# Will this change to a Trainium2 kernel pass its check?

The kernel runs 4 model parts in a row (falcon, t5enc, olmo, t5dec) on the 8 cores of one Trainium2 chip. It is written with Tile and Bass and kept as a source tree under src/, which a build step joins into one file. The check builds it, runs it in the instruction-level simulator with the race detector on, and compares the outputs with a reference. The source before the change passes.

## The change

~~~diff
--- a/src/common/columns.py
+++ b/src/common/columns.py
@@ -1,5 +1,6 @@
 from src.common import norms
 from src.common.dims import ACT, ALU, BF, CORES, D, F32, GROUP, KT, P
+from src.common.exchange import LANES
 from src.common.proj import COLUMN, accumulate
 FLIGHT = 6.5
 def gather(k, spot, own, squares=None, skip=0):
@@ -10,7 +11,7 @@
         every = k.put("squares", [CORES, n], F32, skip=n * 4)
         outs.append(every[:])
     k.lanes[0] += 1
-    with k.tc.collective(replica_groups=GROUP, shared_outs=outs, sems=len(outs), stream=(k.channel, "columns", k.lanes[0] % 2)) as cc:
+    with k.tc.collective(replica_groups=GROUP, shared_outs=outs, sems=len(outs), stream=(k.channel, "columns", k.lanes[0] % LANES)) as cc:
         inc = cc.remote_dma_broadcast_einops(full[:], own.rearrange("p m t -> p (m t)"), remote_sem=cc.sems[0], repeat="R p f -> S p R f")
         if squares is not None:
             cc.remote_dma_broadcast_einops(every[:], squares, remote_sem=cc.sems[1], repeat="R p f -> S (R p) f")
@@ -22,7 +23,7 @@
     _, count, n = own.shape
     full = k.put(spot, [P, CORES, count * n], BF, skip)
     k.lanes[0] += 1
-    with k.tc.collective(replica_groups=GROUP, shared_outs=[full[:]], sems=1, stream=(k.channel, "columns", k.lanes[0] % 2)) as cc:
+    with k.tc.collective(replica_groups=GROUP, shared_outs=[full[:]], sems=1, stream=(k.channel, "columns", k.lanes[0] % LANES)) as cc:
         inc = cc.remote_dma_broadcast_einops(full[:], own.rearrange("p m t -> p (m t)"), remote_sem=cc.sems[0], repeat="R p f -> S p R f")
         cc.wait_inc(cc.sems[0], inc, acquire=[full[:]])
     return full[:].rearrange("p r (j t) -> p r j t", j=count)
--- a/src/common/exchange.py
+++ b/src/common/exchange.py
@@ -10,7 +10,7 @@
     ht = k.put(spot, [P, CORES, count * BLOCK], BF)
     gather(k, ht, hown, [(lo * BLOCK, min(lo + step, count) * BLOCK) for lo in range(0, count, step)])
     return ht
-LANES = 3
+LANES = 4
 def scatter_rows(k, dst, src):
     k.lanes[0] += 1
     with k.tc.collective(replica_groups=GROUP, shared_outs=[dst], sems=1, stream=(k.channel, k.lanes[0] % LANES)) as cc:
--- a/src/common/flip.py
+++ b/src/common/flip.py
@@ -3,7 +3,7 @@
     rows, size = part.rows, part.size
     hown = k.put("hown", [P, part.count, KT, SHARE], BF, skip=part.first * KT * SHARE * 2)
     source = xn[rows, :].rearrange("r (k p) -> r k p" if natural else "r (p k) -> r k p", k=KT)
-    banks = k.ring(k.banks[2:4])
+    banks = k.ring(k.banks[-2:])
     spread = lambda v, half: v[:, half * 8 : half * 8 + 8].unsqueeze(1).unsqueeze(3).to_broadcast([P, part.count, 8, SHARE])
     for half in range(2):
         flat = banks.next([P, 8, size], BF)
--- a/src/common/partial.py
+++ b/src/common/partial.py
@@ -39,8 +39,10 @@
             if len(self.arriving) > 1:
                 yield from self.adds(banks)
     def finish(self, banks):
+        wait = FLIGHT
         while self.arriving:
-            yield idle(FLIGHT, True)
+            yield idle(wait, True)
+            wait = 3.0
             for _, us, _ in self.adds(banks):
                 yield busy(us, True)
 
--- a/src/common/parts.py
+++ b/src/common/parts.py
@@ -20,6 +20,7 @@
         return [(s, min(2, self.last - s)) for s in range(self.first, self.last, 2)]
 ALL = Part(0, 8)
 FALCON_MAIN, FALCON_TAIL = Part(0, 6), Part(6, 8)
+NEXT_MAIN = FALCON_MAIN
 ENC_MAIN, ENC_TAIL = Part(4, 6), Part(0, 4)
 OLMO, DEC = Part(4, 6), Part(4, 5)
 
--- a/src/common/plan.py
+++ b/src/common/plan.py
@@ -28,8 +28,8 @@
     "yrow": _at((ROWS + 16 * KB, 4, "start o_out")),
     "kc": _all(CROSS, 4 * KB),
     "vc": _all(CROSS + 4 * KB, 4 * KB),
-    "ht": _at((HT, 32, "start f_attn"), (HT, 24, "f_out e_qkv"), (HT, 8, "e_out o_qkv")),
-    "ht2": _at((HT + 24 * KB, 8, "f_out e_in"), (HT + 8 * KB, 16, "e_out o_qkv")),
+    "ht": _at((HT, 24, "start e_attn"), (HT, 8, "e_out o_qkv")),
+    "ht2": _at((HT + 24 * KB, 8, "start e_in"), (HT + 8 * KB, 16, "e_out o_qkv")),
     "xt": _at((HT + 24 * KB, 8, "o_in o_mlp"), (HT + 24 * KB, 8, "d_in d_mlp")),
     "mixf": _at((HT, 8, "o_attn o_out"), (HT, 4, "d_self d_cross")),
     "yf": _at((HT + 8 * KB, 8, "o_out o_mlp"), (HT + 4 * KB, 4, "d_self d_mlp")),
@@ -47,7 +47,7 @@
     "qt": _heads(QKV, QKV + 9 * KB),
     "kt": _heads(QKV + 4 * KB, QKV + 10 * KB),
     "v": _heads(QKV + 8 * KB, QKV + 11 * KB),
-    "vt": _at((QKV + 12 * KB, 4, "f_qkv f_qkv"), (QKV + 12 * KB, 4, "e_qkv e_qkv")),
+    "vt": _at((QKV + 12 * KB, 4, "f_qkv f_out"), (QKV + 12 * KB, 4, "e_qkv e_qkv")),
     "hid": _at((QKV, 12, "f_mlp f_mlp"), (QKV, 4, "e_mlp e_mlp"), (QKV, 4, "o_mlp o_mlp"), (QKV, 4, "d_mlp d_mlp")),
     "hid2": _at((QKV + 12 * KB, 4, "f_mlp e_in"), (QKV + 4 * KB, 5, "e_mlp o_out")),
     "memt": _at((WORK, 16, "start f_qkv")),
@@ -83,6 +83,6 @@
     def __init__(self, scores, probs, mix, proj):
         self.scores, self.probs, self.mix, self.proj = scores, probs, mix, proj
 WIDE = AttentionBanks((0, 2), (4, 5), 6, (7,))
-def narrow(half):
-    return AttentionBanks(half[:1], half[2:3], half[3], half)
+TAIL_HIGH = AttentionBanks((4, 6), (2,), 3, HIGH)
+TAIL_LOW = AttentionBanks((0, 2), (4,), 5, LOW)
 
--- a/src/common/show.py
+++ b/src/common/show.py
@@ -4,7 +4,7 @@
 def steps(k, x, out, blocks, after=None):
     if after:
         yield until(lambda: after.done)
-    flips = k.ring(k.banks[2:4])
+    flips = k.ring(k.banks[-2:])
     for b in blocks:
         rows = k.put("orow", [P, D], BF)
         for half in range(2):
--- a/src/falcon/layer.py
+++ b/src/falcon/layer.py
@@ -1,13 +1,15 @@
-from src.common import norms, publish, residual, rows
+from src.common import flip, norms, publish, residual, rows
 from src.common.attention import Attention
-from src.common.chains import Side, fork, idle, join
+from src.common.chains import Side, busy, fork, idle, join
 from src.common.dims import BF, D, F32, P
+from src.common.exchange import BLOCK, gather_blocks
 from src.common.heads_out import HeadsOut
 from src.common.parts import ALL, FALCON_MAIN, FALCON_TAIL
-from src.common.plan import HIGH, LOW, WIDE, narrow
-from src.common.renew import normed
-from src.falcon import alibi, mlp, qkv
+from src.common.plan import HIGH, LOW, TAIL_HIGH, WIDE
+from src.common.renew import GATHER, NORM, normed
+from src.falcon import alibi, mlp
 from src.falcon import config as c
+from src.falcon.qkv import Qkv
 def inputs(k):
     x = rows.load_own(k, k.ins["falcon_x"])
     vecs = k.vectors.load("falcon", "g_a b_a b_q b_k b_v")
@@ -20,26 +22,27 @@
     k = k.at("f_in", HIGH, "main")
     yield fork(memory)
     yield idle(8.0)
-    ht = yield from normed(k, x, ALL, norms.layer_norm, c.EPS, vecs["g_a"], vecs["b_a"])
+    ht, ht2 = yield from all_normed(k, x, vecs)
     k.consts.more()
     k = k.at("f_qkv", LOW)
     gap = alibi.band(k)
     soon()
-    q, keys, v = yield from qkv.steps(k, ht, vecs)
+    qkv = Qkv(k, vecs)
+    yield from qkv.steps(k, ht, FALCON_MAIN)
     yield join(memory)
     k = k.at("f_attn", LOW)
     mixt, x1 = k.put("mixt", [P, 2, c.TOKENS], BF), k.put("x", [P, D], F32)
     bias = lambda i: lambda n, count: (k.consts.pick[32 * n : 32 * n + 2, i, 0:count], bias_rows[32 * n : 32 * n + 2, :])
     def attention(here, part, banks):
         out = HeadsOut(here, part, mixt, here.stream.use("falcon.w_o"), residual.add_to(here, x, x1), here.ring(banks.proj), bias(0))
-        return out, Attention(here, banks, c.HEAD, q, keys, v, lambda qb: qb + 1, lambda h, qb: alibi.of_block(gap, h, qb), 1.0, out.done)
+        return out, Attention(here, banks, c.HEAD, qkv.q, qkv.keys, qkv.v, lambda qb: qb + 1, lambda h, qb: alibi.of_block(gap, h, qb), 1.0, out.done)
     out, heads = attention(k, FALCON_MAIN, WIDE)
     yield from out.beside(heads.steps(FALCON_MAIN.blocks))
     y = k.shared["y0"] = k.put("yrow", [P, D], BF)
     adds = Side(tail_adds(k, Side(tail_mlp(k, x1, vecs, bias))))
-    before = Side(tail_attention(k, attention, adds))
+    before = Side(tail_attention(k, qkv, ht2, attention, adds))
     yield fork(before)
-    k = k.at("f_out", LOW)
+    k = k.at("f_out", LOW[:2])
     yield from out.rest(k.ring())
     ht = yield from normed(k, x1, FALCON_MAIN, norms.layer_norm, c.EPS, vecs["g_m"], vecs["b_m"])
     yield join(before)
@@ -48,9 +51,21 @@
     partial, banks = yield from mlp.steps(k, ht, FALCON_MAIN, "hid", vecs, residual.add_to(k, x1, y), bias(1), adds)
     yield from partial.finish(banks)
     return y, k.shared["tail mlp"]
-def tail_attention(k, attention, adds):
+def all_normed(k, x, vecs):
+    xn = k.put("xn", [P, D], BF)
+    norms.layer_norm(k, x, xn, ALL.rows, c.EPS)
+    yield idle(NORM, True)
+    hown = flip.rows_to_channels(k, xn, ALL, vecs["g_a"], vecs["b_a"])
+    yield busy(1.5)
+    split = FALCON_MAIN.count * BLOCK
+    ht = gather_blocks(k, "ht", hown[:, 0:split], FALCON_MAIN.count)
+    ht2 = gather_blocks(k, "ht2", hown[:, split:], FALCON_TAIL.count)
+    yield idle(GATHER)
+    return ht, ht2
+def tail_attention(k, qkv, ht, attention, adds):
     k = k.at("f_out", HIGH, "tail")
-    out, heads = attention(k, FALCON_TAIL, narrow(HIGH))
+    yield from qkv.steps(k, ht, FALCON_TAIL)
+    out, heads = attention(k, FALCON_TAIL, TAIL_HIGH)
     yield from heads.steps(FALCON_TAIL.blocks)
     yield from out.flush()
     k.shared["tail"] = out
--- a/src/falcon/qkv.py
+++ b/src/falcon/qkv.py
@@ -1,20 +1,21 @@
 from src.common import flip, proj
 from src.common.dims import ALU, BF, HEADS_DIM, P
-from src.common.parts import ALL
 from src.falcon import config as c
-def steps(k, ht, vecs):
-    q, keys, vt = (k.put(spot, [P, 2, c.TOKENS], BF) for spot in ("qt", "kt", "vt"))
-    v = k.put("v", [P, c.BLOCKS, HEADS_DIM], BF)
-    banks, flips = k.ring(k.banks[0:3]), k.ring(k.banks[3:4])
-    def biased(out, bias, scale, tokens):
-        def done(m, psum):
-            k.dve.tensor_scalar(out=out[:, m, tokens], in0=psum[:], scalar1=bias[:, m : m + 1], scalar2=scale, op0=ALU.add, op1=ALU.mult)
-        return done
-    for chunk in ALL.chunks(4):
-        tokens = ALL.tokens(chunk)
-        for name, out, scale in (("v", vt, 1.0), ("q", q, c.SCALE), ("k", keys, 1.0)):
-            w = k.stream.use("falcon.w_" + name)
-            yield from proj.transposed(k, w, range(2), ht, chunk, biased(out, vecs["b_" + name], scale, tokens), banks)
-        flip.columns_to_rows(k, vt, v, tokens, flips)
-    return q, keys, v
+class Qkv:
+    def __init__(self, k, vecs):
+        self.vecs = vecs
+        self.q, self.keys, self.vt = (k.put(spot, [P, 2, c.TOKENS], BF) for spot in ("qt", "kt", "vt"))
+        self.v = k.put("v", [P, c.BLOCKS, HEADS_DIM], BF)
+    def steps(self, k, ht, part):
+        banks, flips = k.ring(k.banks[:-1]), k.ring(k.banks[-1:])
+        def biased(out, bias, scale, tokens):
+            def done(m, psum):
+                k.dve.tensor_scalar(out=out[:, m, tokens], in0=psum[:], scalar1=bias[:, m : m + 1], scalar2=scale, op0=ALU.add, op1=ALU.mult)
+            return done
+        for chunk in part.chunks(4):
+            tokens = part.tokens(chunk)
+            for name, out, scale in (("v", self.vt, 1.0), ("q", self.q, c.SCALE), ("k", self.keys, 1.0)):
+                w = k.stream.use("falcon.w_" + name)
+                yield from proj.transposed(k, w, range(2), ht, chunk, biased(out, self.vecs["b_" + name], scale, tokens), banks)
+            flip.columns_to_rows(k, self.vt, self.v, tokens, flips)
 
--- a/src/olmo/layer.py
+++ b/src/olmo/layer.py
@@ -3,12 +3,13 @@
 from src.common.chains import Side, busy, fork, idle, join
 from src.common.dims import ACT, ALU, BF, F32, KT, P
 from src.common.parts import OLMO
-from src.common.plan import HIGH, LOW, narrow
+from src.common.plan import HIGH, LOW, AttentionBanks
 from src.common.renew import as_is
 from src.common.wide_glu import WideGlu
 from src.olmo import qkv
 from src.olmo import config as c
 from src.olmo.config import Columns
+MAIN_HIGH = AttentionBanks((4, 5), (6,), 7, ())
 def main(k, x, before, vecs, late):
     k = k.at("o_in", HIGH, "main")
     xt = yield from as_is(k, x, OLMO)
@@ -20,7 +21,7 @@
     mixt = k.put("mixt", [P, 2, c.TOKENS], BF)
     def done(qb, flat):
         k.copy(mixt[:, :, qb * P : (qb + 1) * P], flat[:])
-    heads = Attention(k, narrow(HIGH), c.HEAD, q, keys, v, lambda qb: qb + 1, lambda h, qb: k.consts.causal[:, (1 - qb) * P :], c.SCALE, done)
+    heads = Attention(k, MAIN_HIGH, c.HEAD, q, keys, v, lambda qb: qb + 1, lambda h, qb: k.consts.causal[:, (1 - qb) * P :], c.SCALE, done)
     yield from heads.steps(OLMO.blocks)
     mixed = columns.gather(k, "mixf", mixt[:])
     yield fork(Side(publish.steps(k, x, OLMO, k.outs[1], "y1_main"), True))
--- a/src/t5enc/layer.py
+++ b/src/t5enc/layer.py
@@ -4,11 +4,13 @@
 from src.common.dims import ACT, BF, D, F32, P
 from src.common.heads_out import HeadsOut
 from src.common.parts import ENC_MAIN, ENC_TAIL, FALCON_MAIN
-from src.common.plan import HIGH, LOW, narrow
+from src.common.plan import HIGH, LOW, TAIL_LOW, AttentionBanks
 from src.common.renew import normed
-from src.t5enc import bias, qkv
+from src.t5enc import bias
 from src.t5enc import config as c
+from src.t5enc.qkv import Qkv
 TILES = c.OWN_HIDDEN // P
+MAIN_HIGH = AttentionBanks((4, 0), (6, 2), 7, HIGH)
 def main(k, x, before, flat, vecs, late):
     k = k.at("e_in", HIGH, "main")
     ht = yield from normed(k, x, FALCON_MAIN, norms.rms_norm, c.EPS, vecs["g_a"])
@@ -16,22 +18,24 @@
     k = k.at("e_qkv", HIGH)
     yield fork(Side(publish.steps(k, x, FALCON_MAIN, k.outs[0], "y0_main"), True))
     band = bias.band(k, flat)
-    q, keys, v = yield from qkv.steps(k, ht)
+    qkv = Qkv(k)
+    yield from qkv.keys_and_values(k, ht)
     k = k.at("e_attn", HIGH)
     mixt, x1 = k.put("mixt", [P, 2, c.TOKENS], BF), k.put("x", [P, D], F32)
     def attention(here, part, banks):
         out = HeadsOut(here, part, mixt, here.stream.use("t5enc.w_o"), residual.add_to(here, x, x1), here.ring(banks.proj))
-        return out, Attention(here, banks, c.HEAD, q, keys, v, lambda qb: c.BLOCKS, lambda h, qb: bias.of_block(band, h, qb), 1.0, out.done)
-    out, heads = attention(k, ENC_MAIN, narrow(HIGH))
+        return out, Attention(here, banks, c.HEAD, qkv.q, qkv.keys, qkv.v, lambda qb: c.BLOCKS, lambda h, qb: bias.of_block(band, h, qb), 1.0, out.done)
+    out, heads = attention(k, ENC_MAIN, MAIN_HIGH)
     yield from heads.steps(ENC_MAIN.blocks)
     y = k.shared["y1"] = k.put("yrow", [P, D], BF)
     down = Side(tail_down(k))
     after = Side(tail_mlp(k, x1, vecs, down))
     adds = Side(tail_adds(k, after))
-    before = Side(tail_attention(k, attention, adds))
+    before = Side(tail_attention(k, qkv, ht, attention, adds))
     yield fork(before)
-    k = k.at("e_out", HIGH)
+    k = k.at("e_out", HIGH[2:])
     yield from out.rest(k.ring())
+    yield until(lambda: "tail queries" in k.shared)
     ht = yield from normed(k, x1, ENC_MAIN, norms.rms_norm, c.EPS, vecs["g_m"])
     yield join(before)
     k = k.at("e_mlp", HIGH)
@@ -44,9 +48,11 @@
     return y, (after, down)
 def mlp(k, ht, part, spot, x1, y):
     return glu.Glu(k, ACT.Gelu_apprx_tanh, TILES, ht, part, spot, residual.add_to(k, x1, y), glu.weights(k, "t5enc"))
-def tail_attention(k, attention, adds):
+def tail_attention(k, qkv, ht, attention, adds):
     k = k.at("e_out", LOW, "tail")
-    out, heads = attention(k, ENC_TAIL, narrow(LOW))
+    yield from qkv.project(k, "q", ht, (0, 4), k.ring())
+    k.shared["tail queries"] = True
+    out, heads = attention(k, ENC_TAIL, TAIL_LOW)
     yield from heads.steps(ENC_TAIL.blocks)
     yield from out.flush()
     k.shared["tail"] = out
--- a/src/t5enc/qkv.py
+++ b/src/t5enc/qkv.py
@@ -2,21 +2,22 @@
 from src.common.dims import ALU, BF, HEADS_DIM, P
 from src.common.parts import FALCON_MAIN
 from src.t5enc import config as c
-def steps(k, ht):
-    q, keys, vt = (k.put(spot, [P, 2, c.TOKENS], BF) for spot in ("qt", "kt", "vt"))
-    v = k.put("v", [P, c.BLOCKS, HEADS_DIM], BF)
-    banks, flips = k.ring(k.banks[0:3]), k.ring(k.banks[3:4])
-    def scaled(out, scale, tokens):
+class Qkv:
+    def __init__(self, k):
+        self.q, self.keys, self.vt = (k.put(spot, [P, 2, c.TOKENS], BF) for spot in ("qt", "kt", "vt"))
+        self.v = k.put("v", [P, c.BLOCKS, HEADS_DIM], BF)
+    def project(self, k, name, ht, chunk, banks):
+        out, scale, tokens = {"q": (self.q, c.SCALE), "k": (self.keys, 1.0), "v": (self.vt, 1.0)}[name] + (FALCON_MAIN.tokens(chunk),)
         def done(m, psum):
             if scale == 1.0:
                 k.copy(out[:, m, tokens], psum[:])
             else:
                 k.dve.tensor_scalar(out=out[:, m, tokens], in0=psum[:], scalar1=scale, scalar2=None, op0=ALU.mult)
-        return done
-    for chunk in FALCON_MAIN.chunks(4):
-        tokens = FALCON_MAIN.tokens(chunk)
-        for name, out, scale in (("v", vt, 1.0), ("q", q, c.SCALE), ("k", keys, 1.0)):
-            yield from proj.transposed(k, k.stream.use("t5enc.w_" + name), range(2), ht, chunk, scaled(out, scale, tokens), banks)
-        flip.columns_to_rows(k, vt, v, tokens, flips)
-    return q, keys, v
+        yield from proj.transposed(k, k.stream.use("t5enc.w_" + name), range(2), ht, chunk, done, banks)
+    def keys_and_values(self, k, ht):
+        banks, flips = k.ring(k.banks[:-1]), k.ring(k.banks[-1:])
+        for chunk in FALCON_MAIN.chunks(4):
+            for name in "vk" if chunk[0] == 0 else "vqk":
+                yield from self.project(k, name, ht, chunk, banks)
+            flip.columns_to_rows(k, self.vt, self.v, FALCON_MAIN.tokens(chunk), flips)
 
~~~

## Review

The change alters lanes, bank splits, and the plan spots ht, ht2 and vt. Which files does src/ hold, so that the plan and the weight stream can be opened?

~~~text
$ wc -l src/*
    1 src/NAME
  206 src/build.py
   31 src/common/arena.py
   63 src/common/attention.py
   52 src/common/chains.py
   68 src/common/columns.py
   35 src/common/consts.py
   14 src/common/dims.py
   18 src/common/exchange.py
   32 src/common/first.py
   32 src/common/flip.py
   28 src/common/glu.py
   33 src/common/heads_out.py
   33 src/common/kernel.py
    5 src/common/loads.py
   21 src/common/norms.py
   45 src/common/partial.py
   24 src/common/parts.py
   87 src/common/plan.py
   26 src/common/proj.py
   14 src/common/publish.py
   21 src/common/renew.py
    9 src/common/residual.py
   12 src/common/rows.py
    7 src/common/shards.py
   25 src/common/show.py
   22 src/common/softmax.py
   71 src/common/stream.py
   24 src/common/vectors.py
   39 src/common/wide_glu.py
   17 src/falcon/alibi.py
   17 src/falcon/config.py
   71 src/falcon/layer.py
   23 src/falcon/mlp.py
   19 src/falcon/qkv.py
    9 src/main.py
   28 src/olmo/config.py
   62 src/olmo/layer.py
   61 src/olmo/qkv.py
   48 src/schedule.py
   21 src/t5dec/config.py
   82 src/t5dec/layer.py
   40 src/t5dec/memory.py
   16 src/t5enc/bias.py
   18 src/t5enc/config.py
   70 src/t5enc/layer.py
   21 src/t5enc/qkv.py
 1721 total
~~~

The diff moves ht to "start e_attn" and ht2 to "start e_in" in src/common/plan.py. What are the offsets, the phase order and the other spots in the plan around these two?

~~~text
$ cat -n src/common/plan.py | sed -n '1,80p'
1	KB = 1024
2	STAGES = (
3	    "start f_in f_qkv f_attn f_out f_mlp e_in e_qkv e_attn e_out e_mlp "
4	    "o_in o_qkv o_attn o_out o_mlp d_in d_self d_cross d_mlp"
5	).split()
6	CONST, ROWS, CROSS, HT, QKV, WORK, Y, STREAM, TOP = (n * KB for n in (0, 6, 26, 34, 66, 82, 123, 147, 207))
7	def _all(offset, size):
8	    return [(offset, size, "start", "d_mlp")]
9	def _at(*places):
10	    return [(offset, int(size * KB), *when.split()) for offset, size, when in places]
11	def _attn(offset, size):
12	    return _at(*((offset, size, when) for when in ("f_attn f_out", "e_attn e_out", "o_attn o_attn", "d_self d_cross")))
13	def _heads(offset, small):
14	    return _at((offset, 4, "f_qkv f_out"), (offset, 4, "e_qkv e_out"), (small, 1, "o_qkv o_attn"), (small, 1, "d_self d_cross"))
15	SPOTS = {
16	    "ident": _all(CONST, 256),
17	    "sel": _all(CONST + 256, 2048),
18	    "pick": _all(CONST + 2304, 128),
19	    "ones": _all(CONST + 2432, 256),
20	    "causal": _all(CONST + 2688, 512),
21	    "eps": _all(CONST + 3200, 32),
22	    "vecs": _all(CONST + 3232, 992),
23	    "onesf": _all(CONST + 4224, 512),
24	    "stat": _all(CONST + 4736, 1408),
25	    "x": _at((ROWS, 8, "start o_out")),
26	    "xn": _at((ROWS + 8 * KB, 4, "start o_out")),
27	    "hown": _at((ROWS + 12 * KB, 4, "start o_out")),
28	    "yrow": _at((ROWS + 16 * KB, 4, "start o_out")),
29	    "kc": _all(CROSS, 4 * KB),
30	    "vc": _all(CROSS + 4 * KB, 4 * KB),
31	    "ht": _at((HT, 32, "start f_attn"), (HT, 24, "f_out e_qkv"), (HT, 8, "e_out o_qkv")),
32	    "ht2": _at((HT + 24 * KB, 8, "f_out e_in"), (HT + 8 * KB, 16, "e_out o_qkv")),
33	    "xt": _at((HT + 24 * KB, 8, "o_in o_mlp"), (HT + 24 * KB, 8, "d_in d_mlp")),
34	    "mixf": _at((HT, 8, "o_attn o_out"), (HT, 4, "d_self d_cross")),
35	    "yf": _at((HT + 8 * KB, 8, "o_out o_mlp"), (HT + 4 * KB, 4, "d_self d_mlp")),
36	    "x1t": _at((HT + 16 * KB, 8, "o_out d_in")),
37	    "hidf": _at((Y, 24, "o_mlp o_mlp"), (Y, 12, "d_mlp d_mlp")),
38	    "hidf2": _at((HT, 8, "o_mlp o_mlp")),
39	    "squared": _at((QKV + 9 * KB, 4, "o_out o_out"), (ROWS, 4, "o_mlp d_mlp")),
40	    "squares": _at((QKV + 13 * KB, 2, "o_out o_out"), (ROWS + 4 * KB, 2, "o_mlp d_mlp")),
41	    "scale": _at((QKV + 15 * KB, 1, "o_out o_out"), (ROWS + 6 * KB, 1, "o_mlp d_mlp")),
42	    "own": _at((QKV, 1, "o_out o_out"), (ROWS + 8 * KB, 1, "o_mlp d_mlp")),
43	    "own2": _at((ROWS + 9 * KB, 2, "d_in d_mlp")),
44	    "temp": _at((WORK + 24 * KB, 8, "o_out o_out"), (ROWS + 12 * KB, 4, "o_mlp d_in")),
45	    "orow": _at((ROWS + 16 * KB, 4, "d_in d_mlp")),
46	    "h": _at((HT + 8 * KB, 4, "d_in d_mlp")),
47	    "qt": _heads(QKV, QKV + 9 * KB),
48	    "kt": _heads(QKV + 4 * KB, QKV + 10 * KB),
49	    "v": _heads(QKV + 8 * KB, QKV + 11 * KB),
50	    "vt": _at((QKV + 12 * KB, 4, "f_qkv f_qkv"), (QKV + 12 * KB, 4, "e_qkv e_qkv")),
51	    "hid": _at((QKV, 12, "f_mlp f_mlp"), (QKV, 4, "e_mlp e_mlp"), (QKV, 4, "o_mlp o_mlp"), (QKV, 4, "d_mlp d_mlp")),
52	    "hid2": _at((QKV + 12 * KB, 4, "f_mlp e_in"), (QKV + 4 * KB, 5, "e_mlp o_out")),
53	    "memt": _at((WORK, 16, "start f_qkv")),
54	    "memt2": _at((Y, 16, "start f_qkv")),
55	    "mrow": _at((QKV, 16, "start f_in")),
56	    "s": _attn(WORK, 8),
57	    "p": _attn(WORK + 8 * KB, 4),
58	    "pt": _attn(WORK + 12 * KB, 4),
59	    "mix": _attn(WORK + 16 * KB, 1),
60	    "mixt": _at(*((WORK + 20 * KB, 4, when) for when in ("f_attn f_out", "e_attn e_out", "o_attn o_attn", "d_self d_cross"))),
61	    "band": _at((WORK + 24 * KB, 16, "start f_out"), (WORK + 24 * KB, 12, "e_qkv e_out")),
62	    "rope": _at((WORK + 24 * KB, 8, "o_in o_qkv")),
63	    "turned": _at((WORK + 32 * KB, 4, "o_qkv o_qkv")),
64	    "spin": _at((QKV + 12 * KB, 4, "o_qkv o_qkv")),
65	    "junk": _at((QKV, 1, "o_qkv o_qkv")),
66	    "brow": _at((WORK + 40 * KB, 1, "start e_in")),
67	    "gate": _at(*((WORK + 36 * KB, 4, when) for when in ("e_mlp o_out", "o_mlp d_mlp"))),
68	    "ysend": _at((Y + 16 * KB, 8, "start o_out")),
69	    "yrecv": _at((Y, 16, "f_attn o_out")),
70	    "stream": _all(STREAM, TOP - STREAM),
71	    "early": _at((WORK, 24, "f_mlp e_qkv"), (WORK, 24, "e_mlp o_qkv"), (WORK, 24, "o_out d_in")),
72	    "late": _at((WORK + 24 * KB, 8, "f_mlp e_in")),
73	}
74	def check():
75	    at = {s: i for i, s in enumerate(STAGES)}
76	    live = [(name, o, o + n, at[a], at[b]) for name, spots in SPOTS.items() for o, n, a, b in spots]
77	    for i, (name, lo, hi, a, b) in enumerate(live):
78	        assert lo % 32 == 0 and hi <= TOP and a <= b, name
79	        for other, lo2, hi2, a2, b2 in live[:i]:
80	            assert hi <= lo2 or hi2 <= lo or b < a2 or b2 < a, f"{name} and {other} share bytes"
~~~

The diff lets the t5enc tail project its queries on banks LOW from the 24 KB ht. What do the unchanged lines of this layer run beside that tail, and which ht or ht2 do they write?

~~~text
$ cat -n src/t5enc/layer.py | sed -n '1,70p'
1	from src.common import glu, norms, publish, residual
2	from src.common.attention import Attention
3	from src.common.chains import Side, fork, join, until
4	from src.common.dims import ACT, BF, D, F32, P
5	from src.common.heads_out import HeadsOut
6	from src.common.parts import ENC_MAIN, ENC_TAIL, FALCON_MAIN
7	from src.common.plan import HIGH, LOW, narrow
8	from src.common.renew import normed
9	from src.t5enc import bias, qkv
10	from src.t5enc import config as c
11	TILES = c.OWN_HIDDEN // P
12	def main(k, x, before, flat, vecs, late):
13	    k = k.at("e_in", HIGH, "main")
14	    ht = yield from normed(k, x, FALCON_MAIN, norms.rms_norm, c.EPS, vecs["g_a"])
15	    yield join(before)
16	    k = k.at("e_qkv", HIGH)
17	    yield fork(Side(publish.steps(k, x, FALCON_MAIN, k.outs[0], "y0_main"), True))
18	    band = bias.band(k, flat)
19	    q, keys, v = yield from qkv.steps(k, ht)
20	    k = k.at("e_attn", HIGH)
21	    mixt, x1 = k.put("mixt", [P, 2, c.TOKENS], BF), k.put("x", [P, D], F32)
22	    def attention(here, part, banks):
23	        out = HeadsOut(here, part, mixt, here.stream.use("t5enc.w_o"), residual.add_to(here, x, x1), here.ring(banks.proj))
24	        return out, Attention(here, banks, c.HEAD, q, keys, v, lambda qb: c.BLOCKS, lambda h, qb: bias.of_block(band, h, qb), 1.0, out.done)
25	    out, heads = attention(k, ENC_MAIN, narrow(HIGH))
26	    yield from heads.steps(ENC_MAIN.blocks)
27	    y = k.shared["y1"] = k.put("yrow", [P, D], BF)
28	    down = Side(tail_down(k))
29	    after = Side(tail_mlp(k, x1, vecs, down))
30	    adds = Side(tail_adds(k, after))
31	    before = Side(tail_attention(k, attention, adds))
32	    yield fork(before)
33	    k = k.at("e_out", HIGH)
34	    yield from out.rest(k.ring())
35	    ht = yield from normed(k, x1, ENC_MAIN, norms.rms_norm, c.EPS, vecs["g_m"])
36	    yield join(before)
37	    k = k.at("e_mlp", HIGH)
38	    late(k)
39	    main_mlp = mlp(k, ht, ENC_MAIN, "hid", x1, y)
40	    yield from main_mlp.up()
41	    yield join(adds)
42	    yield from main_mlp.down()
43	    yield from main_mlp.rows.finish(main_mlp.banks)
44	    return y, (after, down)
45	def mlp(k, ht, part, spot, x1, y):
46	    return glu.Glu(k, ACT.Gelu_apprx_tanh, TILES, ht, part, spot, residual.add_to(k, x1, y), glu.weights(k, "t5enc"))
47	def tail_attention(k, attention, adds):
48	    k = k.at("e_out", LOW, "tail")
49	    out, heads = attention(k, ENC_TAIL, narrow(LOW))
50	    yield from heads.steps(ENC_TAIL.blocks)
51	    yield from out.flush()
52	    k.shared["tail"] = out
53	    yield fork(adds)
54	def tail_adds(k, after):
55	    k = k.at("e_out", LOW, "tail")
56	    yield from k.shared["tail"].rest(k.ring())
57	    yield fork(after)
58	def tail_mlp(k, x1, vecs, down):
59	    k = k.at("e_out", LOW, "tail")
60	    ht = yield from normed(k, x1, ENC_TAIL, norms.rms_norm, c.EPS, vecs["g_m"], None, "ht2")
61	    k = k.at("e_mlp", LOW)
62	    yield until(lambda: k.stream.has("t5enc.w_down"))
63	    both = k.shared["tail mlp"] = mlp(k, ht, ENC_TAIL, "hid2", x1, k.shared["y1"])
64	    yield from both.up()
65	    yield fork(down)
66	def tail_down(k):
67	    mlp = k.shared["tail mlp"]
68	    yield from mlp.down()
69	    yield from mlp.rows.finish(mlp.banks)
70	    yield fork(Side(publish.steps(k.at("e_mlp", LOW, "publish"), k.shared["y1"], ENC_TAIL, k.outs[1], "y1_tail", lambda: "decoder" in k.shared), True))
~~~

The diff changes the bank tuples handed to Attention, whose scores, probs, mix and proj have fixed slots. How does Attention use each of them, and how long does each tile live?

~~~text
$ cat -n src/common/attention.py | sed -n '1,63p'
1	from src.common.chains import busy
2	from src.common.dims import ALU, BANK, BF, F32, HEADS_DIM, P
3	from src.common.softmax import Softmax
4	class Attention:
5	    def __init__(self, k, banks, e, q, keys, v, key_blocks, band, scale, done):
6	        self.k, self.e, self.q, self.keys, self.v, self.key_blocks, self.band, self.scale, self.done = k, e, q, keys, v, key_blocks, band, scale, done
7	        self.soft, self.heads = Softmax(k), HEADS_DIM // e
8	        self.scores, self.flips, self.mix_bank = k.ring(banks.scores), k.ring(banks.probs), banks.mix
9	        self.pts, self.mixes, self.inverses = k.slots("pt", 2048, 2), k.slots("mix", 512, 2), k.slots("stat", 32, 4, 640)
10	        self.shifts, self.probs, self.ready, self.total, self.out, self.mixed = {}, {}, {}, {}, {}, []
11	    def steps(self, blocks):
12	        work = [(qb, h) for qb in blocks for h in range(self.heads)]
13	        for i in range(len(work) + 3):
14	            if i < len(work):
15	                self._score(*work[i])
16	            if 0 < i <= len(work):
17	                self._weigh(*work[i - 1])
18	            while self.mixed:
19	                self._hand_on(self.mixed.pop())
20	            if 1 < i <= len(work) + 1:
21	                self._flip(*work[i - 2])
22	            if i > 2:
23	                self._mix(*work[i - 3])
24	            yield busy(0.2 + 0.19 * self.key_blocks(work[min(i, len(work) - 1)][0]))
25	        self._hand_on(self.mixed.pop())
26	    def _score(self, qb, h):
27	        k, e, n = self.k, self.e, self.key_blocks(qb)
28	        m, row, keys = h * e // P, h * e % P, n * P
29	        s = self.scores.next([P, keys], F32)
30	        for lo in range(0, keys, BANK):
31	            hi = min(lo + BANK, keys)
32	            k.pe.matmul(s[:, lo:hi], lhsT=self.q[row : row + e, m, qb * P : (qb + 1) * P], rhs=self.keys[row : row + e, m, lo:hi], start=True, stop=True)
33	        if h == 0:
34	            self.total[qb] = self.soft.sums(self.heads)
35	        self.shifts[qb, h] = self.soft.shifted(s, keys, self.band(h, qb), self.scale) if self.band else self.soft.plain(s, keys)
36	    def _weigh(self, qb, h):
37	        self.probs[qb, h] = self.soft.exponentials(*self.shifts.pop((qb, h)), self.total[qb][:, h : h + 1])
38	    def _flip(self, qb, h):
39	        k, p, n = self.k, self.probs.pop((qb, h)), self.key_blocks(qb)
40	        flat, pt = self.flips.next([P, n, P], BF), self.pts.next([P, n, P], BF)
41	        for j in range(n):
42	            k.pe.transpose(out=flat[:, j, :], in_=p[:, j * P : (j + 1) * P], identity=k.consts.ident[:])
43	        k.copy(pt[:], flat[:])
44	        self.ready[qb, h] = pt
45	    def _mix(self, qb, h):
46	        k, e, pt, n = self.k, self.e, self.ready.pop((qb, h)), self.key_blocks(qb)
47	        if h == 0:
48	            self.out[qb] = k.arena.bank(self.mix_bank, [P, HEADS_DIM], F32)
49	        out = self.out[qb]
50	        for j in range(n):
51	            k.pe.matmul(out[:, h * e : (h + 1) * e], lhsT=pt[:, j, :], rhs=self.v[:, j, h * e : (h + 1) * e], start=j == 0, stop=j == n - 1)
52	        if h == self.heads - 1:
53	            inverse, mix = self.inverses.next([P, self.heads], F32), self.mixes.next([P, HEADS_DIM], BF)
54	            k.dve.reciprocal(inverse[:], self.total[qb][:])
55	            weigh = inverse[:].unsqueeze(2).to_broadcast([P, self.heads, e])
56	            k.dve.tensor_tensor(out=mix[:].rearrange("p (h e) -> p h e", e=e), in0=out[:].rearrange("p (h e) -> p h e", e=e), in1=weigh, op=ALU.mult)
57	            self.mixed.append((qb, mix))
58	    def _hand_on(self, mixed):
59	        k, (qb, mix) = self.k, mixed
60	        flat = self.flips.next([P, 2, P], BF)
61	        for m in range(2):
62	            k.pe.transpose(out=flat[:, m, :], in_=mix[:, m * P : (m + 1) * P], identity=k.consts.ident[:])
63	        self.done(qb, flat)
~~~

The layers call stream.use for weights, and the tails now also project queries with them. How does the stream place and load a weight?

~~~text
$ cat -n src/common/stream.py | sed -n '1,71p'
1	from src.common import plan
2	from src.common.arena import size_of
3	from src.common.dims import BF, P
4	from src.common.loads import SHORT, burst
5	UNIT = 8 * plan.KB
6	SEMS = 12
7	class Weight:
8	    def __init__(self, cut, per_unit, tiles):
9	        self.cut, self.per_unit, self.tiles = cut, per_unit, tiles
10	    def part(self, kt, lo, hi):
11	        if self.cut == "tiles":
12	            return self.tiles[kt // self.per_unit][:, kt % self.per_unit, lo:hi]
13	        unit = lo // self.per_unit
14	        return self.tiles[unit][:, kt, lo - unit * self.per_unit : hi - unit * self.per_unit]
15	class Stream:
16	    def __init__(self, k, queue):
17	        self.k, self.queue = k, queue
18	        self.room = plan.SPOTS["stream"][0][1]
19	        self.head, self.weights, self.turn = 0, {}, 0
20	        self.sems = [k.tc.alloc_semaphore(f"stream{i}") for i in range(SEMS)]
21	    def send(self, k, loads):
22	        skips = {}
23	        for key, source, cut, spot in loads:
24	            if spot == "rewind":
25	                self.head, spot = 0, "stream"
26	            if len(source.shape) == 4:
27	                self.weights[key] = self._unit(k, source, spot, skips)
28	                continue
29	            _, k_tiles, n = source.shape
30	            count, size = (k_tiles, n) if cut == "tiles" else (n, k_tiles)
31	            per_unit = min(count, UNIT // (size * size_of(BF)))
32	            tiles = []
33	            for lo in range(0, count, per_unit):
34	                hi = min(lo + per_unit, count)
35	                view = source[:, lo:hi, :] if cut == "tiles" else source[:, :, lo:hi]
36	                place = spot(lo // per_unit) if callable(spot) else spot
37	                tiles.append(self._unit(k, view, place, skips))
38	            self.weights[key] = Weight(cut, per_unit, tiles)
39	    def _unit(self, k, source, spot, skips):
40	        shape = list(source.shape)
41	        size = size_of(BF)
42	        for n in shape[1:]:
43	            size *= n
44	        if spot == "stream":
45	            if self.head + size > self.room:
46	                self.head = 0
47	            skip, self.head = self.head, self.head + size
48	        else:
49	            skip = skips.get(spot, 0)
50	            skips[spot] = skip + size
51	        tile = k.put(spot, shape, BF, skip)
52	        if len(shape) == 4:
53	            moves = [(tile[:, :, j, :], source[:, :, j, :]) for j in range(shape[2])]
54	        elif source.ap[1][0] == shape[2] or shape[2] * size_of(BF) <= SHORT:
55	            moves = [(tile[:], source)]
56	        else:
57	            moves = [(tile[:, j, :], source[:, j, :]) for j in range(shape[1])]
58	        self.load(tile, moves)
59	        return tile
60	    def load(self, tile, moves):
61	        sem = self.sems[self.turn % SEMS]
62	        self.turn += 1
63	        burst(self.k, self.queue, sem, [tile], moves)
64	    def has(self, key):
65	        return key in self.weights
66	    def use(self, key):
67	        return self.weights[key]
68	def by_channel(w):
69	    return w[:, :].rearrange("(p k) n -> p k n", p=P)
70	def by_row(w):
71	    return w[:, :].rearrange("(k p) n -> p k n", p=P)
~~~

How does schedule.py start the layers, and which engines does it keep in order?

~~~text
$ cat -n src/schedule.py | sed -n '1,48p'
1	from concourse import mybir
2	from src.common.chains import Driver, Side
3	from src.common.consts import Consts
4	from src.common.dims import BF, HEADS_DIM, P
5	from src.common.kernel import Kernel
6	from src.common.vectors import Vectors
7	from src.falcon import config as falcon_config
8	from src.falcon import layer as falcon
9	from src.olmo import config as olmo_config
10	from src.olmo import layer as olmo
11	from src.t5dec import config as t5dec_config
12	from src.t5dec import layer as t5dec
13	from src.t5dec import memory
14	from src.t5enc import bias
15	from src.t5enc import config as t5enc_config
16	from src.t5enc import layer as t5enc
17	ORDERED = {mybir.EngineType.PE, mybir.EngineType.Activation, mybir.EngineType.DVE, mybir.EngineType.Pool}
18	def run(tc, ins, outs):
19	    with tc.sbuf_pool(name="arena", bufs=1) as sbuf, tc.psum_pool(name="banks", bufs=1) as psum, tc.manual_schedule(engines=ORDERED):
20	        driver = Driver()
21	        driver.run(program(Kernel(tc, ins, outs, sbuf, psum)))
22	def program(k):
23	    ins = k.ins
24	    send = lambda here, prefix, loads: k.stream.send(here, [(f"{prefix}.{key}", *rest) for key, *rest in loads])
25	    k.consts, k.vectors = Consts(k), Vectors(k)
26	    k.sends, k.receives = k.slots("ysend", 4096, 2), k.at("f_attn").slots("yrecv", 8192, 2)
27	    k.shared.update(kc=k.put("kc", [P, 2, t5dec_config.MEMORY], BF), vc=k.put("vc", [P, memory.BLOCKS, HEADS_DIM], BF))
28	    own = falcon.inputs(k.at("f_in"))
29	    slots = k.slots("mrow", 4096, 4)
30	    first = memory.rows_in(k, range(4), slots)
31	    send(k, "t5dec", t5dec_config.memory_loads(ins))
32	    others = memory.rows_in(k, range(4, memory.BLOCKS), slots)
33	    send(k, "falcon", falcon_config.loads(ins))
34	    load = k.vectors.load
35	    enc_vecs, olmo_vecs, dec_vecs = load("t5enc", "g_a g_m"), load("olmo", "g_a2 g_m2"), load("t5dec", "g_a g_c g_m", True)
36	    flat = bias.skewed(k)
37	    def soon():
38	        k.vectors.start(k.pool)
39	        bias.skew(k, flat)
40	    def in_falcon(here):
41	        send(here, "falcon", falcon_config.late_loads(ins))
42	        send(here, "t5enc", t5enc_config.loads(ins))
43	    def in_t5enc(here):
44	        send(here, "olmo", olmo_config.loads(ins))
45	    y, tail = yield from falcon.main(k, *own, Side(memory.steps(k, first + others)), soon, in_falcon)
46	    y, tail = yield from t5enc.main(k, y, tail, flat, enc_vecs, in_t5enc)
47	    y, last = yield from olmo.main(k, y, tail, olmo_vecs, lambda here: send(here, "t5dec", t5dec_config.loads(ins)))
48	    yield from t5dec.main(k, y, last, dec_vecs)
~~~

The stream places each weight in "stream" or in a named spot such as "early", whose first life in the plan ends at e_qkv. Where does the t5enc config place w_q, now read in e_out, and how large is it?

~~~text
$ cat -n src/t5enc/config.py | sed -n '1,18p'
1	from src.common.dims import CORES, HEADS_DIM
2	from src.common.shards import spec
3	from src.common.stream import by_channel, by_row
4	TOKENS, BLOCKS, HEAD, HIDDEN = 768, 6, 64, 5120
5	HEADS = HEADS_DIM // HEAD
6	OWN_HIDDEN = HIDDEN // CORES
7	EPS = 1e-6
8	SCALE = 0.125
9	DISTANCES = 2 * TOKENS - 1
10	SHARDS = spec("t5enc", columns="w_q w_k w_v w_gate w_up", rows="w_o w_down pos_bias")
11	def loads(ins):
12	    w = lambda name: ins["t5enc_" + name]
13	    for name in ("w_q", "w_k", "w_v"):
14	        yield name, by_channel(w(name)), "tiles", "early"
15	    yield "w_o", by_row(w("w_o")), "tiles", "stream"
16	    yield "w_gate", by_channel(w("w_gate")), "tiles", "rewind"
17	    yield "w_up", by_channel(w("w_up")), "tiles", "stream"
18	    yield "w_down", by_row(w("w_down")), "tiles", "stream"
~~~

The t5enc config places w_q first in "early" at WORK, where "s" also lies from e_attn. Which docs lines say what a tile at a set offset does to an older tile still read later?

~~~text
$ grep -rnE 'offset=|overlap|deadlock|last (use|access|read)' docs
(library or docs, not printed)
~~~

Attention calls Softmax, and the plan spot "s" begins at WORK with 8 KB. Which spots, slots and sizes does softmax.py take during e_attn, so that the overlap with w_q can be settled?

~~~text
$ cat -n src/common/softmax.py | sed -n '1,22p'
1	from src.common.dims import ACT, ALU, BF, F32, P
2	from src.common.norms import FREE
3	HUGE = 3.0e38
4	class Softmax:
5	    def __init__(self, k):
6	        self.k = k
7	        self.scores, self.probs = k.slots("s", 4096, 2), k.slots("p", 2048, 2)
8	        self.low, self.total = k.slots("stat", 32, 8, 256), k.slots("stat", 32, 4, 512)
9	    def sums(self, heads):
10	        return self.total.next([P, heads], F32)
11	    def shifted(self, scores, keys, band, scale):
12	        s, low = self.scores.next([P, keys], F32), self.low.next([P, 1], F32)
13	        self.k.dve.tensor_tensor_reduce(out=s[:], in0=scores[:, 0:keys], in1=band, scale=-scale, scalar=HUGE, op0=ALU.add, op1=ALU.min, accum_out=low[:])
14	        return s[:], low, -1.0
15	    def plain(self, scores, keys):
16	        low = self.low.next([P, 1], F32)
17	        self.k.dve.reduce_max(out=low[:], in_=scores[:, 0:keys], axis=FREE, negate=True)
18	        return scores[:, 0:keys], low, 1.0
19	    def exponentials(self, s, low, sign, total):
20	        p = self.probs.next([P, s.shape[-1]], BF)
21	        self.k.act.activation(out=p[:], in_=s, func=ACT.Exp, bias=low[:], scale=sign, accum_out=total)
22	        return p
~~~

Softmax puts both "s" slots, 4096 bytes apart, at WORK, and w_q takes the first bytes of "early" at WORK. The search pointed to lines 48 to 65 of 02-tile.md. What becomes of a read of the older tile after the newer one is written?

~~~text
$ cat -n docs/trainium-docs/programming-models/02-tile.md | sed -n '44,72p'
(library or docs, not printed)
~~~

The page says a first write waits for the last use of older tiles on its bytes. The bytes overlap by plan line 71 and line 56; the size of w_q depends on dimension constants not yet read. What are D, HEADS_DIM, KT and SHARE, and do other lines use the early spot?

~~~text
$ grep -rnE '^(CORES|D|HEADS_DIM|KT|SHARE|P|BANK)\b|"early"|HEADS_DIM.*=|KT.*=.*P' src
src/common/dims.py:6:P = 128
src/common/dims.py:7:CORES = 8
src/common/dims.py:9:D = 2048
src/common/dims.py:10:KT = D // P
src/common/dims.py:11:SHARE = P // CORES
src/common/dims.py:12:HEADS_DIM = D // CORES
src/common/dims.py:13:BANK = 512
src/common/plan.py:71:    "early": _at((WORK, 24, "f_mlp e_qkv"), (WORK, 24, "e_mlp o_qkv"), (WORK, 24, "o_out d_in")),
src/common/vectors.py:13:        view = source[:].rearrange("(p k) -> p k", k=KT) if n == D and not natural else source[:].rearrange("(m p) -> p m", p=P)
src/common/show.py:19:    flat, mine = k.arena.bank(k.banks[2], [P, 2, P], BF), k.put("own", [P, HEADS_DIM], BF, skip=512)
src/t5dec/config.py:18:        yield name, by_row(w(name)), "tiles", "early"
src/t5dec/layer.py:60:        k.pe.matmul(out[:], lhsT=h[:, kt, :], rhs=w.part(kt, 0, HEADS_DIM), start=kt == 0, stop=kt == KT - 1)
src/olmo/config.py:14:        yield name, by_row(w(name)), "tiles", "early"
src/olmo/qkv.py:16:    raw, part = k.put("rope", [P, c.BLOCKS, 2, HEADS_DIM], F32, skip=2048), k.put("stat", [P, N], F32, skip=1152)
src/olmo/qkv.py:38:            rows = k.put("rope", [P, HEADS_DIM], BF, skip=6144 + 512 * (2 * b + i))
src/t5enc/config.py:14:        yield name, by_channel(w(name)), "tiles", "early"
~~~

HEADS_DIM is 256, so w_q is 16 x 256 x 2 = 8192 bytes. One question for the check is whether the late read of t5enc w_q closes a cycle of waits with the "s" tiles of e_attn.

## Verdict

1. The change moves the t5enc query projection of chunk (0, 4) from e_qkv to tail_attention in e_out. The plan changes ht and ht2 but leaves "early" alone.
2. t5enc/config.py lines 13-14 put w_q first in "early": WORK, 16 x 256 x 2 = 8192 bytes. Plan line 71 ends that spot at e_qkv. The attention "s" slots lie at WORK and WORK + 4096 (plan line 56, softmax.py line 7). Before, the last w_q read preceded the first score.
3. Now ENC_MAIN attention writes "s" on DVE (softmax.py line 13), and the tail matmuls read w_q afterwards. The Tile page makes that write wait for the last use of w_q. schedule.py line 17 keeps PE in program order: the tail matmul stands behind transposes of probabilities computed from "s". DVE waits for PE and PE for DVE: a cycle.
4. ht in t5enc: the wait on "tail queries" precedes the new normed call, so its 24 KB are read before reuse.
5. Open: the collective semaphores with LANES 4, banks 0 and 2 in e_attn beside other sides, and the shorter finish wait. None was worked through to the end. Step 3 weighs most, and the build likely refuses the kernel.

Forecast: deadlock.

## The check

~~~text
tile_stack_falcon_t5_olmo_t5dec_b.py: 45 modules, 1589 lines
E   concourse.bass_interp.DeadlockException: Deadlock detected!
E   Tile stream_424_2184 (needed by I-8131, InstRemoteWaitInc from src/common/loads.py:3) is waiting for a slot of tag 'offset=199680 bytes=8192 bufs=1 align_bytes=32' of pool 'arena' (bufs=1); all of that tag's slots are held by stream_416_2142.
E   Tile stream_780_4686 (needed by I-8181, InstRemoteWaitInc from src/common/loads.py:3) is waiting for a slot of tag 'offset=191488 bytes=8192 bufs=1 align_bytes=32' of pool 'arena' (bufs=1); all of that tag's slots are held by stream_423_2178.
E   Tile stream_775_4661 (needed by I-8156, InstRemoteWaitInc from src/common/loads.py:3) is waiting for a slot of tag 'offset=150528 bytes=8192 bufs=1 align_bytes=32' of pool 'arena' (bufs=1); live tiles on the bytes of that tag's free slots: stream_417_2148, stream_418_2153.
E   Tile stream_776_4666 (needed by I-8161, InstRemoteWaitInc from src/common/loads.py:3) is waiting for a slot of tag 'offset=158720 bytes=8192 bufs=1 align_bytes=32' of pool 'arena' (bufs=1); live tiles on the bytes of that tag's free slots: stream_418_2153, stream_419_2158.
E   Tile stream_777_4671 (needed by I-8166, InstRemoteWaitInc from src/common/loads.py:3) is waiting for a slot of tag 'offset=166912 bytes=8192 bufs=1 align_bytes=32' of pool 'arena' (bufs=1); live tiles on the bytes of that tag's free slots: stream_419_2158, stream_420_2163.
E   Tile stream_778_4676 (needed by I-8171, InstRemoteWaitInc from src/common/loads.py:3) is waiting for a slot of tag 'offset=175104 bytes=8192 bufs=1 align_bytes=32' of pool 'arena' (bufs=1); live tiles on the bytes of that tag's free slots: stream_420_2163, stream_421_2168.
E   Tile stream_779_4681 (needed by I-8176, InstRemoteWaitInc from src/common/loads.py:3) is waiting for a slot of tag 'offset=183296 bytes=8192 bufs=1 align_bytes=32' of pool 'arena' (bufs=1); live tiles on the bytes of that tag's free slots: stream_421_2168, stream_422_2173.
E   Tile s_550_3772 (needed by I-3774, InstCustomDveAnt from src/common/softmax.py:13) is waiting for a slot of tag 'offset=83968 bytes=3072 bufs=1 align_bytes=32' of pool 'arena' (bufs=1); live tiles on the bytes of that tag's free slots: early_413_2127.
E   Tile bank_556_3783 (needed by I-3784, InstMatmult from src/common/attention.py:32) is waiting for a slot of tag 'offset=8192 bytes=4096 bufs=1 align_bytes=32' of pool 'banks' (bufs=1); all of that tag's slots are held by bank_548_3768.
E   If the tiles on a line above must be live at the same time, raise bufs= for their tag or give some of them another tag.
E   If tiles on the same bytes must be live at the same time, give one of them other bytes, for example with offset= or a larger ring window.
Core 0 deadlocked waiting for tile slot stream_424_2184 (space=SB, bytes=1048576, tag=Some("offset=199680 bytes=8192 bufs=1 align_bytes=32_arena_95")) in I-8131
Core 0 deadlocked waiting for tile slot stream_780_4686 (space=SB, bytes=1048576, tag=Some("offset=191488 bytes=8192 bufs=1 align_bytes=32_arena_95")) in I-8181
Core 0 deadlocked waiting for tile slot stream_775_4661 (space=SB, bytes=1048576, tag=Some("offset=150528 bytes=8192 bufs=1 align_bytes=32_arena_95")) in I-8156
Core 0 deadlocked waiting for tile slot stream_776_4666 (space=SB, bytes=1048576, tag=Some("offset=158720 bytes=8192 bufs=1 align_bytes=32_arena_95")) in I-8161
Core 0 deadlocked waiting for tile slot stream_777_4671 (space=SB, bytes=1048576, tag=Some("offset=166912 bytes=8192 bufs=1 align_bytes=32_arena_95")) in I-8166
Core 0 deadlocked waiting for tile slot stream_778_4676 (space=SB, bytes=1048576, tag=Some("offset=175104 bytes=8192 bufs=1 align_bytes=32_arena_95")) in I-8171
Core 0 deadlocked waiting for tile slot stream_779_4681 (space=SB, bytes=1048576, tag=Some("offset=183296 bytes=8192 bufs=1 align_bytes=32_arena_95")) in I-8176
Core 0 deadlocked waiting for tile slot s_550_3772 (space=SB, bytes=393216, tag=Some("offset=83968 bytes=3072 bufs=1 align_bytes=32_arena_95")) in I-3774
Core 0 deadlocked waiting for tile slot bank_556_3783 (space=PSUM, bytes=524288, tag=Some("offset=8192 bytes=4096 bufs=1 align_bytes=32_banks_98")) in I-3784
(cores stuck: [0]; every core's waits and its program are in check.log)
1 failed
~~~

## Finding the cause

The message names s_550 waiting on early_413 at offset 83968, which is 82 x 1024 = WORK, and that agrees with the w_q overlap. A cure would move spots; which banks and tiles does the publish side take beside e_attn?

~~~text
$ cat -n src/common/publish.py | sed -n '1,14p'
1	from src.common import first
2	from src.common.chains import idle, until
3	from src.common.dims import BF, CORES, D, P, SHARE
4	def steps(k, y, part, out, name, when=None):
5	    every = k.nc.dram_tensor(name, [CORES, part.size, D], BF)
6	    first.send(k, every, y[part.rows, :], lambda rank: every[rank])
7	    yield idle(30.0, True)
8	    if when:
9	        yield until(when)
10	    def store():
11	        for j, block in enumerate(part.blocks):
12	            dst = out[block * P : (block + 1) * P, :].rearrange("(r t) f -> r t f", t=SHARE)
13	            k.pool.dma_start(out=dst, in_=every[:, j * SHARE : (j + 1) * SHARE, :], max_dma_last_dim=2 * D)
14	    first.on_first(k, store)
~~~

The cure could put the e_attn "s" slots at HT + 24 KB: which put calls name the spots s, ht2, xt and early?

~~~text
$ grep -rnE '"(s|ht2|xt|early|late)"' src
src/common/proj.py:9:    out = k.put("xt", [P, KT, count * P], BF)
src/common/plan.py:32:    "ht2": _at((HT + 24 * KB, 8, "start e_in"), (HT + 8 * KB, 16, "e_out o_qkv")),
src/common/plan.py:33:    "xt": _at((HT + 24 * KB, 8, "o_in o_mlp"), (HT + 24 * KB, 8, "d_in d_mlp")),
src/common/plan.py:56:    "s": _attn(WORK, 8),
src/common/plan.py:71:    "early": _at((WORK, 24, "f_mlp e_qkv"), (WORK, 24, "e_mlp o_qkv"), (WORK, 24, "o_out d_in")),
src/common/plan.py:72:    "late": _at((WORK + 24 * KB, 8, "f_mlp e_in")),
src/common/softmax.py:7:        self.scores, self.probs = k.slots("s", 4096, 2), k.slots("p", 2048, 2)
src/t5dec/config.py:18:        yield name, by_row(w(name)), "tiles", "early"
src/olmo/config.py:14:        yield name, by_row(w(name)), "tiles", "early"
src/olmo/layer.py:40:    y = k.at("d_in").put("xt", [P, KT, c.TOKENS], BF)
src/falcon/config.py:17:    yield "w_down", by_row(ins["falcon_w_down"]), "tiles", lambda unit: "late" if unit == 3 else "stream"
src/falcon/layer.py:62:    ht2 = gather_blocks(k, "ht2", hown[:, split:], FALCON_TAIL.count)
src/falcon/layer.py:80:    ht = yield from normed(k, x1, FALCON_TAIL, norms.layer_norm, c.EPS, vecs["g_m"], vecs["b_m"], "ht2")
src/t5enc/config.py:14:        yield name, by_channel(w(name)), "tiles", "early"
src/t5enc/layer.py:66:    ht = yield from normed(k, x1, ENC_TAIL, norms.rms_norm, c.EPS, vecs["g_m"], None, "ht2")
~~~

The output prints several tile waits. Does check.log show which instruction loads early_413?

~~~text
$ grep -rnE 'early_41[0-9]|bank_548|stream_416' check.log
25455:I-2130:  SP DMACopy out=[sym_ap(early_413_2127)] in=[sym_ap(t5enc_w_q)] queue=qSPDynamicHW mode=Copy oob_is_err=True cce_op=AluOpType.bypass single_packet=False ant_dge_precooked=True  update:S[stream10]+=16 layer=timed_kernel
25458:I-2135:  SP DMACopy out=[sym_ap(early_414_2132)] in=[sym_ap(t5enc_w_k)] queue=qSPDynamicHW mode=Copy oob_is_err=True cce_op=AluOpType.bypass single_packet=False ant_dge_precooked=True  update:S[stream11]+=16 layer=timed_kernel
25461:I-2140:  SP DMACopy out=[sym_ap(early_415_2137)] in=[sym_ap(t5enc_w_v)] queue=qSPDynamicHW mode=Copy oob_is_err=True cce_op=AluOpType.bypass single_packet=False ant_dge_precooked=True  update:S[stream0]+=16 layer=timed_kernel
25464:I-2145:  SP DMACopy out=[sym_ap(stream_416_2142)] in=[sym_ap(t5enc_w_o)] queue=qSPDynamicHW mode=Copy oob_is_err=True cce_op=AluOpType.bypass single_packet=False ant_dge_precooked=True  update:S[stream1]+=16 layer=timed_kernel
25465:I-2146:  SP DMACopy out=[sym_ap(stream_416_2142)] in=[sym_ap(t5enc_w_o)] queue=qSPDynamicHW mode=Copy oob_is_err=True cce_op=AluOpType.bypass single_packet=False ant_dge_precooked=True  update:S[stream1]+=16 layer=timed_kernel
27747:E   Tile stream_424_2184 (needed by I-8131, InstRemoteWaitInc from src/common/loads.py:3) is waiting for a slot of tag 'offset=199680 bytes=8192 bufs=1 align_bytes=32' of pool 'arena' (bufs=1); all of that tag's slots are held by stream_416_2142.
27754:E   Tile s_550_3772 (needed by I-3774, InstCustomDveAnt from src/common/softmax.py:13) is waiting for a slot of tag 'offset=83968 bytes=3072 bufs=1 align_bytes=32' of pool 'arena' (bufs=1); live tiles on the bytes of that tag's free slots: early_413_2127.
27755:E   Tile bank_556_3783 (needed by I-3784, InstMatmult from src/common/attention.py:32) is waiting for a slot of tag 'offset=8192 bytes=4096 bufs=1 align_bytes=32' of pool 'banks' (bufs=1); all of that tag's slots are held by bank_548_3768.
~~~

The check.log lines show that I-2130 loads t5enc_w_q into early_413 and that I-3774 writes s_550; publish uses a DRAM tensor. Does a spot for w_q through e_out, with "s" moved for t5enc, remove the cycle?

The message names s_550, written by DVE at softmax.py line 13, waiting on early_413 at offset 83968 = 82 x 1024, which is WORK. check.log I-2130 loads t5enc_w_q into early_413. t5enc/config.py lines 13-14 put w_q first in "early", whose life in plan line 71 ends at e_qkv, while "s" takes WORK from e_attn. The change made tail_attention of t5enc/layer.py project the tail queries in e_out, so w_q has readers after the first scores. The write of s_550 waits for these matmuls, and they stand on PE behind the attention matmuls, which include I-3784, blocked because bank_548 is still to be read by I-3774. Of the stream tiles, stream_424 waits for stream_416, which holds t5enc w_o; the other six wait for stream_417 to stream_423.

~~~diff
--- a/src/common/plan.py
+++ b/src/common/plan.py
@@ -53,7 +53,7 @@
     "memt": _at((WORK, 16, "start f_qkv")),
     "memt2": _at((Y, 16, "start f_qkv")),
     "mrow": _at((QKV, 16, "start f_in")),
-    "s": _attn(WORK, 8),
+    "s": _at((WORK, 8, "f_attn f_out"), (HT + 24 * KB, 8, "e_attn e_out"), (WORK, 8, "o_attn o_attn"), (WORK, 8, "d_self d_cross")),
     "p": _attn(WORK + 8 * KB, 4),
     "pt": _attn(WORK + 12 * KB, 4),
     "mix": _attn(WORK + 16 * KB, 1),
@@ -68,7 +68,8 @@
     "ysend": _at((Y + 16 * KB, 8, "start o_out")),
     "yrecv": _at((Y, 16, "f_attn o_out")),
     "stream": _all(STREAM, TOP - STREAM),
-    "early": _at((WORK, 24, "f_mlp e_qkv"), (WORK, 24, "e_mlp o_qkv"), (WORK, 24, "o_out d_in")),
+    "early": _at((WORK + 8 * KB, 16, "f_mlp e_qkv"), (WORK, 24, "e_mlp o_qkv"), (WORK, 24, "o_out d_in")),
+    "queries": _at((WORK, 8, "f_mlp e_out")),
     "late": _at((WORK + 24 * KB, 8, "f_mlp e_in")),
 }
 def check():
--- a/src/t5enc/config.py
+++ b/src/t5enc/config.py
@@ -10,7 +10,8 @@
 SHARDS = spec("t5enc", columns="w_q w_k w_v w_gate w_up", rows="w_o w_down pos_bias")
 def loads(ins):
     w = lambda name: ins["t5enc_" + name]
-    for name in ("w_q", "w_k", "w_v"):
+    yield "w_q", by_channel(w("w_q")), "tiles", "queries"
+    for name in ("w_k", "w_v"):
         yield name, by_channel(w(name)), "tiles", "early"
     yield "w_o", by_row(w("w_o")), "tiles", "stream"
     yield "w_gate", by_channel(w("w_gate")), "tiles", "rewind"
~~~

The build will likely get past s_550 and the kernel will likely pass: w_q keeps its 8 KB at WORK until e_out, and the t5enc scores lie at HT + 24 KB, where the plan has ht2 until e_in and xt from o_in. The items left open, mainly the four lanes, could still fail in the simulator.

~~~text
tile_stack_falcon_t5_olmo_t5dec_b.py: 45 modules, 1591 lines
Relative error of output 0 in the simulator: 5.224e-03
Relative error of output 1 in the simulator: 6.659e-03
Relative error of output 2 in the simulator: 7.666e-03
Relative error of output 3 in the simulator: 8.632e-03
1 passed
~~~

The fix was run again with one part left out at a time (lines of the changed kernel):
- src/common/plan.py:56: needed; without it: E   AssertionError: queries and s share bytes
- src/common/plan.py:71: needed; without it: E   KeyError: 'queries'
- src/t5enc/config.py:13: needed; without it: E   AssertionError: early: [128, 16, 256] at 16384 takes more than 16384 bytes

## Why

In the changed src/t5enc/layer.py, tail_attention projects queries with w_q in e_out, after the ENC_MAIN attention steps. The w_q tile and the "s" slots shared bytes at WORK. The build's deadlock shows DVE's I-3774 (softmax.py:13) waiting to write s_550 on the bytes of early_413, w_q's tile, and PE's I-3784 waiting for bank_548, which I-3774 reads. The tail matmuls that read w_q stand behind I-3784 on PE, kept in order by src/schedule.py. The patch kept the late projection, gave both separate bytes and passed; the part-by-part runs stopped at assertions or a KeyError, so none isolates either move. Shared bytes held before the change, where w_q's last read preceded the first t5enc score; with later reads, shared bytes failed and separate bytes passed.

Read before the verdict: src/common/plan.py:1-80, src/t5enc/layer.py:1-70, src/common/attention.py:1-63, src/common/stream.py:1-71, src/schedule.py:1-48, src/t5enc/config.py:1-18, src/common/softmax.py:1-22, docs/trainium-docs/programming-models/02-tile.md:44-72.
